# Will this change to a Trainium2 kernel pass its check?

The kernel runs 4 model parts in a row (deberta, vae, musicgen, opt350) on the 8 cores of one Trainium2 chip. It is written with Tile and Bass and kept as a source tree under src/, which a build step joins into one file. The check builds it, runs it in the instruction-level simulator with the race detector on, and compares the outputs with a reference. The source before the change passes.

## The change

~~~diff
--- a/src/schedule.py
+++ b/src/schedule.py
@@ -52,11 +52,11 @@
 def between(k, m, o):
     musicgen.load(k, m, "down")
     opt350.load(k, o, "k_past")
-    k.consts.cast()
-    for p in (k.vp, k.mp, k.op):
-        p.turn(7)
 def beside_vae(k, d, e, m, o):
     def first():
+        k.consts.cast()
+        for p in (k.vp, k.mp, k.op):
+            p.turn(7)
         turn_back.run(k, d)
         k.stream.hold(e.norms[0].got[:])
         opt350.load(k, o, "v_past")
--- a/src/vae/layer.py
+++ b/src/vae/layer.py
@@ -14,9 +14,9 @@
     with Exchange(k, [got[0][:], got[1][:], got[2][:], v.got_x[:], v.rows[:]], 5) as x:
         conv.first_stats(k, v, y0T)
         x.gather(0, got[0][:], v.norms[0].pay[:])
-        conv.prepare(k, v)
         tables.load(k, tables.SILU)
         beside[0]()
+        conv.prepare(k, v)
         conv.first(k, v, y0T)
         x.gather(1, got[1][:], v.norms[1].pay[:])
         beside[1]()
~~~

## Review

The change moves consts.cast and three turn(7) calls from between() into first() of beside_vae, and moves conv.prepare behind beside[0]() in src/vae/layer.py. What does src/schedule.py hold around these functions?

~~~text
$ cat -n src/schedule.py | sed -n '1,80p'
1	from contextlib import ExitStack
2	from src.common import tables
3	from src.common.arena import Arena
4	from src.common.consts import Consts
5	from src.common.map import PARAMS
6	from src.common.params import Params
7	from src.common.section import Sections
8	from src.common.stream import Stream
9	from src.common.warm import keep_warm
10	from src.deberta import layer as deberta
11	from src.deberta import load as deberta_load
12	from src.deberta import turn_back
13	from src.deberta.config import VECTORS as DEBERTA_VECTORS
14	from src.deberta.plan import Plan as DebertaPlan
15	from src.musicgen import embed
16	from src.musicgen import layer as musicgen
17	from src.musicgen import output as musicgen_output
18	from src.musicgen.config import VECTORS as MUSICGEN_VECTORS
19	from src.musicgen.plan import Plan as MusicgenPlan
20	from src.opt350 import attention as opt_attention
21	from src.opt350 import layer as opt350
22	from src.opt350.config import VECTORS as OPT_VECTORS
23	from src.opt350.plan import Plan as OptPlan
24	from src.vae import edges
25	from src.vae import layer as vae
26	from src.vae import output as vae_output
27	from src.vae.config import VECTORS as VAE_VECTORS
28	from src.vae.plan import Plan as VaePlan
29	class Kernel:
30	    def __init__(self, tc, ins, outs, stack):
31	        self.tc, self.nc, self.ins, self.outs = tc, tc.nc, ins, outs
32	        self.arena = Arena(tc, stack)
33	        self.consts = Consts(self.nc, self.arena, 0)
34	        self.sections = Sections(tc, self.nc)
35	        self.stream = Stream(tc, self.nc.sync, "stream", 12)
36	        self.start = Stream(tc, self.nc.scalar, "start", 2)
37	        self.side = Stream(tc, self.nc.gpsimd, "side", 4)
38	    def read_index(self):
39	        self.parity_v = self.nc.vector.partition_id() % 2
40	        self.rank_g = self.nc.gpsimd.partition_id()
41	        self.parity_g = self.rank_g % 2
42	def params(k, layer, prefix, names, slot):
43	    vectors = [(n, k.ins[prefix + n] if n != "time" else k.ins[prefix + n][0, :]) for n in names]
44	    return Params(k, layer, vectors, PARAMS + 512 * slot, k.side)
45	def after_norm(k, m, e):
46	    musicgen.load(k, m, "mem", "co", "up")
47	    edges.load(k, e)
48	    k.consts.load_rest(k.side)
49	    k.vp = params(k, "v", "vae_", VAE_VECTORS, 1)
50	    k.mp = params(k, "m", "musicgen_", MUSICGEN_VECTORS, 2)
51	    k.op = params(k, "o", "opt350_", OPT_VECTORS, 3)
52	def between(k, m, o):
53	    musicgen.load(k, m, "down")
54	    opt350.load(k, o, "k_past")
55	    k.consts.cast()
56	    for p in (k.vp, k.mp, k.op):
57	        p.turn(7)
58	def beside_vae(k, d, e, m, o):
59	    def first():
60	        turn_back.run(k, d)
61	        k.stream.hold(e.norms[0].got[:])
62	        opt350.load(k, o, "v_past")
63	    def second():
64	        embed.keys_of_memory(k, m)
65	        k.stream.hold(e.norms[1].got[:])
66	        opt350.load(k, o, "q", "k", "v", "o")
67	    def third():
68	        k.stream.hold(e.got_x[:])
69	        opt350.load(k, o, "up")
70	    return first, second, third
71	def last_stores(k, m, e, only):
72	    vae_output.store_output(k, e, only)
73	    musicgen_output.store(k, m)
74	def run(tc, ins, outs):
75	    with ExitStack() as stack:
76	        stack.enter_context(tc.manual_schedule())
77	        k = Kernel(tc, ins, outs, stack)
78	        nc = k.nc
79	        d, e, m, o = DebertaPlan(k.arena), VaePlan(k.arena), MusicgenPlan(k.arena), OptPlan(k.arena)
80	        k.read_index()
~~~

These lines show between() with opt350.load before the cast and turns, and first() starting with turn_back.run and a stream hold. In src/vae/layer.py conv.first_stats and gather 0 run before beside[0](), so both now precede cast and turn(7). Which constants and parameters do first_stats, prepare and first read or write in src/vae/conv.py?

~~~text
$ cat -n src/vae/conv.py | sed -n '1,80p'
1	from concourse import mybir
2	from src.common import tables
3	from src.common.warm import keep_warm
4	from src.vae import edges, groupnorm
5	from src.vae.config import KB, MINE, RUN
6	ALU, ACT = mybir.AluOpType, mybir.ActivationFunctionType
7	def runs(t):
8	    return t.rearrange("p b (u t) -> p b u t", u=2)
9	def tokens(y0T):
10	    return y0T[:, 0:KB, :].rearrange("p b (h t) -> p b h t", h=2)[:, :, :, 16:80]
11	def first_stats(k, v, y0T):
12	    nc, x, g = k.nc, tokens(y0T), v.norms[0]
13	    junk = v.junk[:].rearrange("p i b (u t) -> p i b u t", u=2)
14	    with k.sections.open("v_stats") as s:
15	        for b in range(KB):
16	            s.act.up(nc.scalar.activation(junk[:, 0, b], x[:, b], ACT.Identity, accum_out=g.pay[:, b:b + 1]))
17	            s.dve.up(nc.vector.tensor_tensor_reduce(junk[:, 1, b], x[:, b], x[:, b], 1.0, 0.0, ALU.mult, ALU.add, g.pay[:, KB + b:KB + b + 1]))
18	        edges.put(k, s, g, x)
19	        for e in (s.act, s.dve):
20	            e.last(y0T, g.pay, v.junk)
21	        s.pool.last(y0T, g.pay)
22	def prepare(k, v):
23	    nc = k.nc
24	    nc.vector.tensor_tensor(v.b_time[:], k.vp.span("b_c1c", KB), k.vp.span("time", KB), ALU.add)
25	    nc.vector.tensor_reduce(v.valid[:], v.edge[:], mybir.AxisListType.X, ALU.add)
26	def convolve(k, v, n, src, keep, finish):
27	    nc, g = k.nc, v.norms[n]
28	    gain, bias = (k.vp.span(name + "_r" + str(n + 1), KB) for name in ("g", "b"))
29	    with k.sections.open(f"v_conv{n}") as s:
30	        pe, act, dve = s.pe, s.act, s.dve
31	        keep_warm(k, 6, 6 if n == 0 else 0)
32	        edges.mask(k, s.pool, v, g, (0, 1), nc.gpsimd)
33	        done = groupnorm.combine(k, s, v, n, gain, bias)
34	        edges.pick(k, s, v, g)
35	        act.after(dve, done)
36	        own = []
37	        for b in range(KB):
38	            out = v.h[:, b, :, 1:RUN + 1]
39	            own.append(act.up(nc.scalar.activation(out, src[:, b], ACT.Silu, bias=g.b[:, b:b + 1], scale=g.a[:, b:b + 1])))
40	            if b == 1:
41	                ends = edges.activate(k, s, v, g)
42	        def step(m, j, a, start, stop):
43	            ps = k.arena.bank(m)[:, 0:MINE]
44	            return nc.tensor.matmul(ps, v.w_c[n][:, j, a, 128 * m:128 * m + 128], v.h[:, a, :, j:j + RUN], start=start, stop=stop)
45	        if n == 1:
46	            tables.load(k, tables.LN_EXP)
47	        keep_warm(k, 6, 10)
48	        for a in range(KB):
49	            pe.after(act, own[a])
50	            for m in range(KB):
51	                step(m, 1, a, a == 0, False)
52	        pe.after(dve, ends)
53	        for m in range(KB):
54	            for a in range(KB):
55	                for j in (0, 2):
56	                    mm = step(m, j, a, False, a == KB - 1 and j == 2)
57	            pe.up(mm)
58	            keep(s, m, k.arena.bank(m)[:, 0:MINE])
59	        s.pe.last(v.w_c[n], v.h, g.sums, k.consts.all32, k.consts.eye, k.arena.psum)
60	        s.pool.last(g.got, v.edge, v.picked)
61	        s.act.last(v.h, v.ends, g.a, g.b)
62	        groupnorm.combined(s, g, v.edge, v.picked, v.ends, v.valid, v.h, k.vp.cols, k.arena.psum)
63	        finish(s)
64	def first(k, v, y0T):
65	    g = v.norms[1]
66	    def keep(s, m, ps):
67	        s.act.after(s.pe)
68	        s.dve.after(s.act, s.act.up(k.nc.scalar.activation(v.y[:, m, :], ps, ACT.Identity, bias=v.b_time[:, m:m + 1], accum_out=g.pay[:, m:m + 1])))
69	        s.dve.up(k.nc.vector.tensor_tensor_reduce(v.junk[:, 1, m, :], v.y[:, m, :], v.y[:, m, :], 1.0, 0.0, ALU.mult, ALU.add, g.pay[:, KB + m:KB + m + 1]))
70	    def finish(s):
71	        s.pool.after(s.act)
72	        edges.put(k, s, g, runs(v.y[:]))
73	        s.pool.last(v.y, g.pay)
74	        s.act.last(y0T, v.y, v.b_time, g.pay, k.arena.psum)
75	        s.dve.last(v.y, v.junk, g.pay)
76	    convolve(k, v, 0, tokens(y0T), keep, finish)
77	def second(k, v, y0T):
78	    g, x = v.norms[2], tokens(y0T)
79	    def keep(s, m, ps):
80	        pair = lambda t: t.rearrange("p (u t) -> p u t", u=2)
~~~

src/vae/conv.py shows first_stats without consts or vp, prepare reading vp at line 24, and convolve reading vp and listing all32 and eye. What do Params and turn(7) in src/common/params.py write, and which PSUM bank do they use?

~~~text
$ cat -n src/common/params.py | sed -n '1,70p'
1	from src.common.arena import BF, F32
2	class Params:
3	    def __init__(self, k, layer, vectors, offset, stream):
4	        self.k = k
5	        self.first, rows, pieces = {}, 0, []
6	        for name, vec in vectors:
7	            self.first[name] = rows
8	            n = vec.shape[0]
9	            full, part = divmod(n, 128)
10	            if full:
11	                pieces.append((slice(rows, rows + full), 128, vec[0:full * 128].rearrange("(a b) -> a b", b=128)))
12	            if part:
13	                pieces.append((slice(rows + full, rows + full + 1), part, vec[full * 128:n].unsqueeze(0)))
14	            rows += full + (part > 0)
15	        assert rows <= 128
16	        self.rows = rows
17	        self.raw = k.arena.place(f"{layer}_rows", [rows, 128], BF, offset)
18	        self.cols = k.arena.place(f"{layer}_cols", [128, rows], F32, offset + 256)
19	        if any(width < 128 for _, width, _ in pieces):
20	            k.nc.vector.memset(self.raw[:], 0.0)
21	        stream.load(self.raw, *((self.raw[at, 0:width], source) for at, width, source in pieces))
22	    def turn(self, bank):
23	        k = self.k
24	        ps = k.arena.bank_bf(bank)[:, 0:self.rows]
25	        k.nc.tensor.transpose(ps, self.raw[:], k.consts.eye[0:self.rows, 0:self.rows])
26	        k.nc.vector.tensor_copy(self.cols[:], ps)
27	    def col(self, name, i=0, p0=0, p1=128):
28	        c = self.first[name] + i
29	        return self.cols[p0:p1, c:c + 1]
30	    def span(self, name, n):
31	        c = self.first[name]
32	        return self.cols[:, c:c + n]
~~~

turn() transposes into the given bank, here bank 7, and copies to cols with vector; raw and cols are placed at a fixed offset in the arena. What do cast() and load_rest in src/common/consts.py read and write, and where is each constant placed?

~~~text
$ cat -n src/common/consts.py | sed -n '1,80p'
1	import numpy as np
2	from src.common.arena import BF, F32
3	MASKED = -1.0e30
4	EPS = 1e-5
5	def tables():
6	    p = np.arange(128)
7	    eye = np.eye(128)
8	    block16 = (p[:, None] // 16 == p[None, :] // 16).astype(float)
9	    token = 64 * (p // 32 % 2) + 32 * (p // 64) + p % 32
10	    causal = np.where(token[:, None] >= token[None, :], 0.0, MASKED)
11	    fold = (p[:, None] % 16 == np.arange(16)[None, :]).astype(float)
12	    head = (p[:, None] // 64 == np.arange(2)[None, :]).astype(float)
13	    same = (p[:, None] // 2 == np.arange(24)[None, :]).astype(float)
14	    spread = (p[:, None] % 2 == p[None, :] // 64).astype(float)
15	    return dict(eye=eye, block16=block16, causal=causal, fold=fold, head=head, same=same, spread=spread)
16	class Consts:
17	    def __init__(self, nc, arena, offset):
18	        self.nc = nc
19	        all_tables = tables()
20	        self.rest = [k for k in all_tables if k != "eye"]
21	        widths = {k: v.shape[1] for k, v in all_tables.items()}
22	        total = sum(widths[k] for k in self.rest)
23	        self.eye32 = arena.place("eye32", [128, 128], F32, offset)
24	        self.eye = arena.place("eye", [128, 128], BF, offset + 512)
25	        self.ones = arena.place("ones", [128, 128], BF, offset + 768)
26	        self.eps = arena.place("eps", [128, 1], F32, offset + 1024)
27	        self.all32 = arena.place("tables32", [128, total], F32, offset + 1056)
28	        low = -(-(offset + 1056 + 4 * total) // 32) * 32
29	        self.all = arena.place("tables", [128, total], BF, low)
30	        self.eye_data = nc.inline_tensor(all_tables["eye"].astype(np.float32), name="eye_table")
31	        self.rest_data = nc.inline_tensor(np.concatenate([all_tables[k] for k in self.rest], 1).astype(np.float32), name="rest_table")
32	        at = 0
33	        for k in self.rest:
34	            setattr(self, k + "32", self.all32[:, at:at + widths[k]])
35	            setattr(self, k, self.all[:, at:at + widths[k]])
36	            at += widths[k]
37	    def load_eye(self, stream):
38	        nc = self.nc
39	        nc.vector.memset(self.ones[:], 1.0)
40	        nc.vector.memset(self.eps[:], EPS)
41	        stream.load(self.eye32, (self.eye32[:], self.eye_data[:, :]))
42	        nc.vector.tensor_copy(self.eye[:], self.eye32[:])
43	    def load_rest(self, stream):
44	        stream.load(self.all32, (self.all32[:], self.rest_data[:, :]))
45	    def cast(self):
46	        self.nc.gpsimd.tensor_copy(self.all[:], self.all32[:])
~~~

cast() is a gpsimd copy from all32 to all, with eye at its own place, so users of the bf16 tables need it first. How does src/deberta/turn_back.py lay out its sections and banks, now that bank 7 turns stand right before it?

~~~text
$ cat -n src/deberta/turn_back.py | sed -n '1,50p'
1	from src.deberta.config import HALF, KB
2	from src.deberta.steps import scale_block
3	def run(k, d):
4	    nc = k.nc
5	    source = lambda m: d.y0T[:, m, :] if m < 4 else d.y0T_rest[:, m - 4, :]
6	    with k.sections.open("d_turn_back") as s:
7	        for b in (4, 5):
8	            scale_block(k, s.dve, s.act, d.y0T_rest[:, b - 4, :], d.work[:, b, :], k.dp.col("g_m", b), k.dp.col("b_m", b))
9	        s.dve.last(d.work, d.y0T_rest, k.dp.cols)
10	        s.pe.after(s.dve)
11	        for p in range(2):
12	            ps = k.arena.bank_bf(p)[0:HALF, 0:KB * 128]
13	            for m in range(KB):
14	                mm = nc.tensor.transpose(ps[:, 128 * m:128 * m + 128], source(m)[:, HALF * p:HALF * p + HALF], k.consts.eye[:])
15	            s.act.after(s.pe, s.pe.up(mm))
16	            s.act.up(nc.scalar.copy(d.y0[:, p, :], ps))
17	        s.pe.last(d.y0T, d.y0T_rest, k.arena.psum, k.consts.eye)
18	        s.act.last(d.y0, k.arena.psum)
~~~

turn_back uses banks 0 and 1; sections end with last(...) on tiles, and k.arena.psum is passed as one object. How does src/common/section.py order one section against the next and against instructions outside?

~~~text
$ cat -n src/common/section.py | sed -n '1,80p'
1	ENGINES = ("tensor", "scalar", "vector", "gpsimd", "sync")
2	class Steps:
3	    def __init__(self, engine, sem, done):
4	        self.engine, self.sem, self.done, self.n = engine, sem, done, 0
5	    def up(self, inst, by=1):
6	        inst.then_inc(self.sem, by)
7	        self.n += by
8	        return self.n
9	    def after(self, other, n=None):
10	        if n != 0:
11	            self.engine.wait_ge(other.sem, other.n if n is None else n)
12	    def last(self, *tensors):
13	        assert self.n, "nothing counted yet"
14	        self.done.setdefault((self.sem, self.n), []).extend(t if hasattr(t, "space") and hasattr(t, "ap") and not hasattr(t, "alloc_name") else t[:] for t in tensors)
15	class Sections:
16	    def __init__(self, tc, nc, sets=2):
17	        self.tc, self.nc, self.turn = tc, nc, 0
18	        self.sets = [{e: tc.alloc_semaphore(f"step_{e}_{i}") for e in ENGINES[:4]} for i in range(sets)]
19	        self.dma = {}
20	    def open(self, name, dma=()):
21	        sems = self.sets[self.turn % len(self.sets)]
22	        self.turn += 1
23	        for d in dma:
24	            if d not in self.dma:
25	                self.dma[d] = self.tc.alloc_semaphore(f"dma_{d}")
26	        return Section(self, name, sems, {d: self.dma[d] for d in dma})
27	class Section:
28	    def __init__(self, owner, name, sems, dma):
29	        self.done = {}
30	        self.guard = owner.tc.tile_critical(name=name, done=self.done)
31	        nc = owner.nc
32	        self.pe, self.act, self.dve, self.pool = (Steps(getattr(nc, e), sems[e], self.done) for e in ENGINES[:4])
33	        self.dma = {d: Steps(nc.sync, sem, self.done) for d, sem in dma.items()}
34	    def __enter__(self):
35	        self.guard.__enter__()
36	        return self
37	    def __exit__(self, *error):
38	        return self.guard.__exit__(*error)
~~~

Sections alternate between two semaphore sets per opening, and the section order v_stats, d_turn_back, v_conv0 is untouched. How does src/common/map.py divide SBUF among params and layer tiles, and which regions follow PARAMS?

~~~text
$ cat -n src/common/map.py | sed -n '1,80p'
1	PARAMS = 5_376
2	EDGES = 7_424
3	VAE_WEIGHTS = 7_936
4	MUSICGEN_WORK = VAE_WEIGHTS
5	OPT_WORK = 33_408
6	DEBERTA_UP = VAE_WEIGHTS + 40_960
7	OPT_WEIGHTS = DEBERTA_UP
8	MUSICGEN_DOWN = OPT_WEIGHTS + 16_384
9	DEBERTA_DOWN = DEBERTA_UP + 36_864
10	VAE_WORK = DEBERTA_DOWN
11	DEBERTA_TOKENS = DEBERTA_DOWN + 36_864
12	OPT_DOWN = DEBERTA_TOKENS
13	OPT_TURNED = DEBERTA_TOKENS + 8_192
14	HOME_1 = DEBERTA_TOKENS + 18_432
15	DEBERTA_HEADS = DEBERTA_TOKENS + 30_720
16	MUSICGEN_WEIGHTS = DEBERTA_HEADS
~~~

src/common/map.py gives PARAMS 5376 to EDGES 7424, before the layer areas. Which tiles does src/vae/plan.py place, and do v.norms got, got_x, rows, b_time, valid or junk share bytes with what the moved code touches?

~~~text
$ cat -n src/vae/plan.py | sed -n '1,70p'
1	from src.common.arena import BF, F32
2	from src.common.map import EDGES, HOME_1, VAE_WEIGHTS, VAE_WORK
3	from src.vae.config import DIM, KB, MINE, PAY, RUN
4	class Norm:
5	    def __init__(self, at, n, o):
6	        self.pay = at(f"v_pay{n}", [128, PAY], F32, o)
7	        self.got = at(f"v_got{n}", [128, 8, PAY], F32, o + 128)
8	        self.sums = at(f"v_sums{n}", [128, 2 * KB], F32, o + 896)
9	        self.mean = at(f"v_mean{n}", [128, 2, KB], F32, o + 928)
10	        self.t = at(f"v_t{n}", [128, 3, KB], F32, o + 960)
11	        self.a = at(f"v_a{n}", [128, KB], F32, o + 1_024)
12	        self.b = at(f"v_b{n}", [128, KB], F32, o + 1_056)
13	class Plan:
14	    def __init__(self, arena):
15	        at, o = arena.place, VAE_WEIGHTS
16	        self.w_c = [at(f"v_w_c{i}", [128, 3, KB, DIM], BF, o + 12_288 * i) for i in range(2)]
17	        o += 24_576
18	        self.w = {n: at(f"v_w_{n}", [128, KB, DIM], BF, o + 4_096 * i) for i, n in enumerate("qkvo")}
19	        self.w_kT = at("v_w_kT", [128, KB, DIM], BF, VAE_WEIGHTS)
20	        o = VAE_WORK
21	        self.got_x = at("v_got_x", [128, 8, KB, MINE], BF, o)
22	        self.xr = at("v_xr", [128, 8, DIM], BF, o + 8_192)
23	        o += 16_384
24	        self.norms = [Norm(at, n, o + 1_088 * n) for n in range(3)]
25	        o += 3_264
26	        self.h = at("v_h", [128, KB, 2, RUN + 2], BF, o)
27	        self.y = at("v_y", [128, KB, MINE], F32, o + 1_056)
28	        self.x1 = at("v_x1", [128, KB, MINE], F32, o + 3_104)
29	        o += 5_152
30	        self.edge = at("v_edge", [128, 4, 32], F32, EDGES)
31	        self.picked = at("v_picked", [128, KB, 4, 32], F32, o)
32	        self.ends = at("v_ends", [128, KB, 4], F32, o + 2_048)
33	        self.valid = at("v_valid", [128, 4], F32, o + 2_112)
34	        self.b_time = at("v_b_time", [128, KB], F32, o + 2_144)
35	        self.top = at("v_top", [128, 4], F32, o + 2_176)
36	        self.q = at("v_q", [128, KB, MINE], BF, o)
37	        self.h3 = at("v_h3", [128, KB, MINE], BF, o + 1_024)
38	        o += 2_208
39	        self.x1b = at("v_x1b", [128, KB, MINE], BF, o)
40	        self.qk = at("v_qk", [128, KB, MINE], BF, o + 1_024)
41	        self.junk = at("v_junk", [128, 2, KB, MINE], BF, o + 2_048)
42	        self.p = at("v_p", [128, 8 * MINE], BF, o + 2_048)
43	        self.pT = at("v_pT", [128, 8, MINE], BF, o + 4_096)
44	        self.mix = at("v_mix", [128, KB, MINE], BF, o + 6_144)
45	        self.y1T = at("v_y1T", [128, KB, MINE], BF, o + 7_168)
46	        self.y1 = at("v_y1", [128, DIM], BF, o + 2_048)
47	        self.odd = at("v_odd", [64, DIM], BF, o + 3_072)
48	        self.rows = at("v_rows", [128, DIM], BF, o + 8_192)
49	        self.home = at("v_home", [MINE, 8, DIM], BF, HOME_1)
~~~

src/vae/plan.py puts v_b_time, v_valid and v_pay0 into VAE_WORK, equal to DEBERTA_DOWN, so prepare may overwrite deberta weights there. src/common/params.py names raw v_rows for the layer v, and src/vae/plan.py names the shared out v_rows too. Hazards: a done count read after its set is reused, bank 7, the raw rows. What do docs say about done counts?

~~~text
$ grep -rnE 'done=|\bdone\b.*(wait|count|sema)|(reuse|reset|clear)[a-z]*.*semaphore' docs
(library or docs, not printed)
~~~

The grep pointed to docs/trainium-docs/programming-models/02-tile.md, which describes sections with done=. What do those lines require of later accesses, of sections that share a semaphore, and of tiles left out of the map?

~~~text
$ cat -n docs/trainium-docs/programming-models/02-tile.md | sed -n '114,172p'
(library or docs, not printed)
~~~

For sections with done=, the Tile page has the count of a listed semaphore run on until the context closes, and makes an instruction behind the section, if it depends on what the body did with a listed tile, wait until the values listed for that tile are reached, so a reused set is likely no loss. Which PSUM bank does src/vae/groupnorm.py combine use, and does it read bank 7, vp or the cast tables?

~~~text
$ cat -n src/vae/groupnorm.py | sed -n '1,60p'
1	from concourse import mybir
2	from src.common.roots import inverse_root
3	from src.vae.config import EPS, GROUP, KB, STATS
4	ALU, ACT = mybir.AluOpType, mybir.ActivationFunctionType
5	def combine(k, s, v, n, gain, bias, on_act=False):
6	    nc, g = k.nc, v.norms[n]
7	    pe, dve = s.pe, s.dve
8	    flat = lambda t: t[:].rearrange("p a b -> p (a b)")
9	    dve.up(nc.vector.tensor_reduce(g.sums[:], g.got[:, :, 0:STATS].rearrange("p r c -> p c r"), mybir.AxisListType.X, ALU.add))
10	    pe.after(dve)
11	    ps = k.arena.bank(7)[:, 0:STATS]
12	    dve.after(pe, pe.up(nc.tensor.matmul(ps, k.consts.block1632, g.sums[:], start=True, stop=True)))
13	    dve.up(nc.vector.tensor_scalar(flat(g.mean), ps, 1.0 / GROUP, None, ALU.mult))
14	    square, var, t = (g.t[:, i, :] for i in range(3))
15	    mean = g.mean[:, 0, :]
16	    dve.after(dve)
17	    dve.up(nc.vector.tensor_tensor(square, mean, mean, ALU.mult))
18	    dve.after(dve)
19	    dve.up(nc.vector.tensor_tensor(var, g.mean[:, 1, :], square, ALU.subtract))
20	    dve.after(dve)
21	    dve.up(nc.vector.tensor_scalar(var, var, 0.0, EPS, ALU.max, ALU.add))
22	    if on_act:
23	        s.act.after(dve)
24	        s.act.up(nc.scalar.activation(var, var, ACT.Ln))
25	        s.act.after(s.act)
26	        dve.after(s.act, s.act.up(nc.scalar.activation(square, var, ACT.Exp, scale=-0.5)))
27	    else:
28	        dve.after(dve)
29	        inverse_root(nc, dve, var, square, t)
30	        dve.after(dve)
31	    dve.up(nc.vector.tensor_tensor(g.a[:], square, gain, ALU.mult))
32	    dve.after(dve)
33	    dve.up(nc.vector.tensor_tensor(t, mean, g.a[:], ALU.mult))
34	    dve.after(dve)
35	    return dve.up(nc.vector.tensor_tensor(g.b[:], bias, t, ALU.subtract))
36	def combined(s, g, *more):
37	    s.dve.last(g.got, g.sums, g.mean, g.t, g.a, g.b, *more)
~~~

combine uses bank 7 and block1632 from all32. Which lines anywhere in src read the bf16 tables that cast() fills, by their names without the 32 suffix, and does one precede the moved cast?

~~~text
$ grep -rnE '(consts|\bc)\.(all|block16|causal|fold|head|same|spread)\b|getattr\(' src
src/opt350/layer.py:6:            t = getattr(o, n)
src/musicgen/output.py:19:            s.act.after(s.pe, s.pe.up(nc.tensor.matmul(ps, k.consts.fold, m.got_rows[:, cols], start=True, stop=True)))
src/musicgen/output.py:21:        s.pe.last(k.consts.all, m.got_rows, k.arena.psum)
src/common/section.py:32:        self.pe, self.act, self.dve, self.pool = (Steps(getattr(nc, e), sems[e], self.done) for e in ENGINES[:4])
src/build.py:52:            if ours and (n not in self.tree.body or getattr(n, "level", 0)):
src/build.py:85:        at = f"{path_of(self.name)}:{getattr(n, 'lineno', 0)}"
src/build.py:116:            outer = [*a.defaults, *filter(None, a.kw_defaults), *getattr(n, "decorator_list", ())]
src/build.py:117:            outer += [x for x in (*(y.annotation for y in args), getattr(n, "returns", None)) if x]
~~~

The grep over src shows fold in src/musicgen/output.py as the one printed bf16 table use, far after first(). Still open is the shared name v_rows of the raw vae parameters and the shared out. Does the changed kernel build, run and match the reference?

## Verdict

1. The cast and three bank 7 turns move from between() into first(), inside the VAE Exchange after gather 0; prepare moves behind turn_back.
2. Early readers: first_stats reads neither vp nor bf16 tables (conv.py 11-21). prepare (conv.py 24) follows the turns; the fold read that the grep printed is in musicgen/output.py 19.
3. Bank 7: turn_back uses 0 and 1; combine uses 7 (groupnorm.py 11) in a section listing psum. In a section with done=, a body instruction is held back for work done earlier on its tensors (Tile page, line 153).
4. prepare writes v_b_time and v_valid in VAE_WORK, which map.py sets equal to DEBERTA_DOWN, now after turn_back reuses a semaphore set. With done=, the count of a listed semaphore runs on until the context closes (page line 157), so the reuse likely loses no wait. v_conv0 reads both later.
5. Open and weightiest: Params line 17 and vae/plan.py line 48 both name v_rows, and the turn now reads the raw rows after the Exchange that shares the other is entered. Offsets are 5376 + 512 = 5888 against the area beyond VAE_WORK, so bytes differ.
6. Result: passes.

Forecast: passes.

## The check

~~~text
tile_stack_deberta_vae_musicgen_opt350.py: 48 modules, 1985 lines
Relative error of output 0 in the simulator: 2.821e-03
Relative error of output 1 in the simulator: 3.840e-03
Relative error of output 2 in the simulator: 4.702e-03
Relative error of output 3 in the simulator: 8.836e-03
1 passed
~~~

## What the pass rests on

The run passed with relative errors from 2.821e-03 to 8.836e-03, so the shared name v_rows did no harm in it. prepare reads vp.cols at src/vae/conv.py line 24, and turn(7) now writes them inside beside[0](). With prepare put ahead of beside[0]() and the turns left where they are, does the kernel still pass?

The order of conv.prepare after beside[0]() in src/vae/layer.py guards its reads of k.vp.span("b_c1c") and k.vp.span("time") at src/vae/conv.py line 24. turn(7) in src/common/params.py lines 22 to 26 writes these columns with a vector copy, and the change runs it in first(). With prepare ahead, its read stands before the copy in program order, so prepare adds columns that nothing has written. The kernel should fail with a read of uninitialized SBUF, without a race or a deadlock.

~~~diff
--- a/src/vae/layer.py
+++ b/src/vae/layer.py
@@ -15,8 +15,8 @@
         conv.first_stats(k, v, y0T)
         x.gather(0, got[0][:], v.norms[0].pay[:])
         tables.load(k, tables.SILU)
+        conv.prepare(k, v)
         beside[0]()
-        conv.prepare(k, v)
         conv.first(k, v, y0T)
         x.gather(1, got[1][:], v.norms[1].pay[:])
         beside[1]()
~~~

Bad read: the simulator stops at the vector tensor_tensor of prepare, src/vae/conv.py line 24, because v_cols is read uninitialized; the build succeeds, and no race or deadlock message appears.

~~~text
tile_stack_deberta_vae_musicgen_opt350.py: 48 modules, 1985 lines
E   concourse.bass_interp.WorkerFailure: Worker process crashed during simulation: 1 (exit code 1), 2 (exit code 1), 3 (exit code 1), 4 (exit code 1), 5 (exit code 1), 6 (exit code 1), 7 (exit code 1), 8 (exit code 1)
E   Worker 1 raised RuntimeError: Attempt to read data for sbuf tensor timed_kernel/v_cols_1723 (id: 207) accessed memory that's uninitialized [len(self.mem_ids) = 211]
E   caused by RuntimeError: in instruction I-2235: OpDebugInfo(OpDebugInfoData { op_name: None, tensorizer_id: None, filename: Some("tile_stack_deberta_vae_musicgen_opt350.py"), lineno: Some(1763), bass_funcname: Some("vae_conv__prepare"), kernel_name: Some("test_tile_stack_deberta_vae_musicgen_opt350:timed_kernel"), 
E   (The other workers' errors are in this exception's `raised`, and on stderr.)
1 failed
~~~

## Why

The change moves the three turn(7) calls from between() into first() in src/schedule.py, and in src/vae/layer.py it moves conv.prepare behind beside[0](), which runs them. In src/common/params.py, turn() transposes the raw rows into bank 7 and copies them into cols with a vector tensor_copy; prepare reads two spans of those columns at src/vae/conv.py line 24. The changed kernel passed; with only prepare put ahead of beside[0](), worker 1 reported an uninitialized read of v_cols in vae_conv__prepare. The runs do not isolate the moved cast, the reuse of bank 7 or the shared name v_rows. To carry away: prepare's read of v_cols held where the turn that fills v_cols came earlier in program order, and failed as uninitialized where that turn came later.

Read before the verdict: src/schedule.py:1-80, src/vae/conv.py:1-80, src/common/params.py:1-70, src/common/consts.py:1-80, src/deberta/turn_back.py:1-50, src/common/section.py:1-80, src/common/map.py:1-80, src/vae/plan.py:1-70, docs/trainium-docs/programming-models/02-tile.md:114-172, src/vae/groupnorm.py:1-60.
